# Will this change to a Trainium2 kernel pass its check?

The kernel runs 3 model parts in a row (bertb, ebf, cerebras) on the 8 cores of one Trainium2 chip. It is written with Tile and Bass and kept as a source tree under src/, which a build step joins into one file. The check builds it, runs it in the instruction-level simulator with the race detector on, and compares the outputs with a reference. The source before the change passes.

## The change

~~~diff
--- a/src/bertb/attend.py
+++ b/src/bertb/attend.py
@@ -4,7 +4,7 @@
 from src.common import exchange
 from src.common.mm import accumulate
 from src.common.types import ACT, ALU, AX
-CHUNKS = (("a", 0, 256), ("a", 256, 512), ("a", 768, 512), ("b", 256, 480), ("b", 0, 256))
+CHUNKS = (("a", 1024, 256), ("a", 512, 512), ("b", 256, 480), ("a", 0, 512), ("b", 0, 256))
 KEYS = ((0, 512), (512, 512), (1024, 256))
 N_KEY = T // 128
 N_UNIT = sum(-(-q // 128) for _, _, q in CHUNKS)
@@ -85,9 +85,11 @@
     num, rinv = k.arena.bank(mix_bank(c), 64, nq), t["rinv"][:, 0:nq]
     nc.vector.wait_ge(s.act, n.act + 2 * c + 2)
     if head == "a":
+        if q0 == 0:
+            nc.vector.wait_ge(s.pool, n.pool + 1)
         nc.vector.tensor_tensor(t["mixa"][:, q0 : q0 + nq], num, rinv, ALU.mult).then_inc(att["mv"], 1)
         return
-    dve = n.dve + 2 * (c - 3)
+    dve = n.dve + 2 * (c // 2 - 1)
     for half in range(2):
         nc.vector.tensor_scalar(t["kept"][:, half, 0:nq], rinv, t["par"][0:64, 1 - half : 2 - half], None, ALU.mult).then_inc(s.dve, 1)
     for half in range(2):
@@ -122,7 +124,8 @@
     nc.scalar.preload_act_table_set("natural_log_exp_and_others")
     nc.scalar.wait_ge(s.pe, n.pe)
     nc.vector.wait_ge(s.pe, n.pe)
-    nc.vector.memset(k.t["mixa"][:, T:], 0.0)
+    for edge in (slice(SEG0 - 4, SEG0), slice(T, T + 8)):
+        nc.vector.memset(k.t["mixa"][:, edge], 0.0)
     for c in range(3):
         for piece in PIECES[4 * c : 4 * c + 4]:
             run(k, (score, *piece))
@@ -144,7 +147,7 @@
                 inverse(k, n, c - 1)
                 mix(k, n, c - 1)
             for item in ahead(c, i):
-                if item == (score, 3, 0, 0):
+                if item == (score, 2, 0, 0):
                     nc.tensor.wait_ge(s.dve, n.dve)
                 run(k, item)
             if i == 6 and c + 1 < len(CHUNKS):
@@ -156,21 +159,24 @@
     inverse(k, n, c)
     mix(k, n, c)
     return n._replace(act=n.act + 2 * len(CHUNKS), dve=n.dve + 4)
-def send_a(k, n):
+def send_segs(k, n):
     nc, s, t = k.nc, k.s, k.t
+    nc.gpsimd.wait_ge(s.att["mv"], 2)
+    nc.gpsimd.wait_ge(s.pool, n.pool)
+    segs = windows(t["mixa"], SEG0 - 4, 40).rearrange("p (g r) q -> p g r q", g=3)
+    nc.gpsimd.tensor_copy(t["send"][0:64, :, 64:].rearrange("p r (g q) -> p g r q", g=3), segs).then_inc(s.pool, 1)
     nc.gpsimd.wait_ge(s.att["mv"], 3)
-    nc.gpsimd.wait_ge(s.pool, n.pool)
-    send = t["send"][0:64]
-    nc.gpsimd.tensor_copy(send[:, :, 0:64], t["mixa"][:, 0:SEG0].rearrange("p (r q) -> p r q", r=8)).then_inc(s.pool, 1)
-    segs = windows(t["mixa"], SEG0 - 4, 40).rearrange("p (g r) q -> p g r q", g=3)
-    nc.gpsimd.tensor_copy(send[:, :, 64:].rearrange("p r (g q) -> p g r q", g=3), segs).then_inc(s.pool, 1)
-    nc.gpsimd.wait_ge(s.pool, n.pool + 2)
-    scatter(k, slice(0, 64), "mix0a")
-    return n._replace(pool=n.pool + 2)
-def send_b(k):
-    k.nc.gpsimd.wait_ge(k.s.att["mv"], len(CHUNKS))
-    scatter(k, slice(64, 128), "mix0b")
-def scatter(k, rows, sem):
-    t = k.t
-    exchange.scatter(k, t["recv"][rows, :, 0:LOC], t["send"][rows].rearrange("p r q -> p (r q)"), sem, "R p (S f) -> S p R f")
+    nc.gpsimd.wait_ge(s.pool, n.pool + 1)
+    scatter(k, slice(64, LOC), "mix0a")
+    return n._replace(pool=n.pool + 1)
+def send_rest(k, n):
+    nc, s, t = k.nc, k.s, k.t
+    nc.gpsimd.wait_ge(s.att["mv"], 4)
+    nc.gpsimd.tensor_copy(t["send"][0:64, :, 0:64], t["mixa"][:, 0:SEG0].rearrange("p (r q) -> p r q", r=8)).then_inc(s.pool, 1)
+    nc.gpsimd.wait_ge(s.att["mv"], 5)
+    nc.gpsimd.wait_ge(s.pool, n.pool + 1)
+    scatter(k, slice(0, 64), "mix0b")
+    return n._replace(pool=n.pool + 1)
+def scatter(k, cols, sem):
+    exchange.scatter(k, k.t["recv"][:, :, cols], k.t["send"][:, :, cols], sem, "R p S f -> S p R f")
 
--- a/src/bertb/ffn.py
+++ b/src/bertb/ffn.py
@@ -1,7 +1,7 @@
 from src.bertb.config import LOC, WIDE
 from src.bertb.plan import ATT, B_DOWN, B_O
 from src.common import stream
-from src.common.mm import accumulate, pair, warm
+from src.common.mm import accumulate, pair
 from src.common.types import ACT
 from src.common.vec import column
 COLS = (slice(0, 64), slice(64, WIDE))
@@ -31,11 +31,9 @@
     wo = [k.u[f"bertb_wo{h}"] for h in range(2)]
     for w in wo:
         stream.arrived(nc.tensor, s, w)
-    warm(k, 5, 10)
-    nc.tensor.wait_ge(s.rx["mix0a"], 16)
-    nc.tensor.wait_ge(s.rx["mix0b"], 16)
     nc.tensor.wait_ge(s.pool, n.pool)
     for i in ORDER:
+        nc.tensor.wait_ge(s.rx["mix0b" if i == 0 else "mix0a"], 16)
         for r in range(8):
             for b, ps in enumerate(halves(k, i, 2 * i)):
                 w = wo[r % 2].tensor[:, r // 2, 384 * b : 384 * b + 384]
@@ -66,14 +64,16 @@
             accumulate(nc, ps, [(t["ones"][:, 0:m], bias)], stop=False)
             for c in range(3):
                 accumulate(nc, ps[:, 128 * c : 128 * c + 128], [(t["x1T"][:, 3 * b + c, COLS[i]], t["ident"][:])], start=False, stop=False)
-    for h in range(24):
-        w = k.u[f"bertb_down{h // 6}"]
-        if h % 6 == 0:
-            stream.arrived(nc.tensor, s, w)
-        nc.tensor.wait_ge(s.act, n.act + h + 1)
-        for i in ORDER:
+    for i in ORDER:
+        for h in range(24):
+            w = k.u[f"bertb_down{h // 6}"]
+            if i == ORDER[0]:
+                if h % 6 == 0:
+                    stream.arrived(nc.tensor, s, w)
+                nc.tensor.wait_ge(s.act, n.act + h + 1)
             for b, ps in enumerate(halves(k, i, 4 + 2 * i)):
-                op = accumulate(nc, ps, [(t["hidT"][:, h, COLS[i]], w.tensor[:, h % 6, 384 * b : 384 * b + 384])], start=False, stop=h == 23)
+                part = w.tensor[:, h % 6, 384 * b : 384 * b + 384]
+                op = accumulate(nc, ps, [(t["hidT"][:, h, COLS[i]], part)], start=False, stop=h == 23)
             if h == 23 or (h % 6 == 5 and i == ORDER[1]):
                 op.then_inc(s.pe, 1)
     return n._replace(pe=n.pe + 29, act=n.act + 24)
--- a/src/bertb/plan.py
+++ b/src/bertb/plan.py
@@ -57,6 +57,6 @@
         out.append(Unit(f"bertb_up{b}", [128, 6, 768], by_chunks(src, 3), PE_UP + 6 * b + 6))
     for b in range(4):
         src = down[768 * b : 768 * b + 768, :].rearrange("(k p) n -> p k n", p=128)
-        out.append(Unit(f"bertb_down{b}", [128, 6, D], by_chunks(src, 3), PE_DOWN + b + 1 + b // 3))
+        out.append(Unit(f"bertb_down{b}", [128, 6, D], by_chunks(src, 3), PE_DOWN + b + 2))
     return out
 
--- a/src/schedule.py
+++ b/src/schedule.py
@@ -26,24 +26,26 @@
         t = consts.tensors(arena) | bertb_plan.tensors(arena) | ebf_plan.tensors(arena) | cer_plan.tensors(arena)
         shapes = {"y0": [1280, 768], "y1": [768, 768], "y1_all": [256, 768], "xpad": [264, 768], "pbpad": [12, ebf_plan.PB]}
         dram = {name: nc.dram_tensor(f"{name}_rows", shape, BF16) for name, shape in shapes.items()}
-        pid = nc.sync.partition_id()
-        units = stream.place(arena, bertb_plan.units(ins) + ebf_plan.units(ins, dram["pbpad"], pid) + cer_plan.units(ins, pid))
-        k = Kernel(nc, sems.alloc(tc), t, units, arena, ins, dram)
+        k = Kernel(nc, sems.alloc(tc), t, {}, arena, ins, dram)
         done = {(k.s.done, 1): [dram["y0"][:]], (k.s.done, 2): [dram["y1"][:]], (k.s.done, 3): [t["y2_all0"][:]]}
-        rest = [x[:] for name, x in t.items() if name != "y2_all0"] + [u.tensor[:] for u in units.values()]
-        done[k.s.done, 4] = rest + [arena.psum[:]] + [dram[x][:] for x in ("y1_all", "xpad", "pbpad")]
+        rest = done[k.s.done, 4] = [x[:] for name, x in t.items() if name != "y2_all0"] + [arena.psum[:]]
+        rest += [dram[x][:] for x in ("y1_all", "xpad", "pbpad")]
         with tc.tile_critical(name="stack", done=done):
+            first_loads(k)
+            pid = nc.sync.partition_id()
+            k.u.update(stream.place(arena, bertb_plan.units(ins) + ebf_plan.units(ins, dram["pbpad"], pid) + cer_plan.units(ins, pid)))
+            rest += [u.tensor[:] for u in k.u.values()]
             n = bertb(k, pid)
             n = ebf(k, n, pid)
             cerebras(k, n, pid)
         store(tc, outs, dram, t)
+def first_loads(k):
+    load.first_sync(k)
+    load.first_act(k)
+    consts.load_id(k.nc, k.s, k.t)
 def bertb(k, pid):
     nc, s, t = k.nc, k.s, k.t
-    n = Counts()
-    consts.load_id(nc, s, t)
-    load.first_act(k)
-    load.first_sync(k)
-    n = consts.emit(nc, s, n, t)
+    n = consts.emit(nc, s, Counts(), t)
     load.first_pool(k)
     load.rows_sync(k)
     load.own_sync(k, pid)
@@ -54,8 +56,8 @@
     n = project.frames(k, n)
     n = project.emit(k, n)
     n = attend.emit(k, n)
-    n = attend.send_a(k, n)
-    attend.send_b(k)
+    n = attend.send_segs(k, n)
+    n = attend.send_rest(k, n)
     n = ffn.pads(k, n)
     load.late_sync(k)
     ebf_load.rows(k, n.pool)
@@ -69,7 +71,7 @@
     before_up = n
     ffn.up(k, n)
     n = ffn.down(k, before_up)
-    n = norms.norm_m1(k, n, bertb_plan.PE_END - 1)
+    n = norms.norm_m1(k, n, bertb_plan.PE_DOWN + 1)
     return taps.select(k, n)
 def ebf(k, n, pid):
     n = norm_in.emit(k, n)
~~~

## Review

The change edits the attention chunks and reorders the send of the mixed rows. This reads lines 81 to 160 of src/bertb/attend.py: which waits guard mixa, kept, send and the score banks before the change?

~~~text
$ cat -n src/bertb/attend.py | sed -n '81,160p'
81	    k.nc.scalar.activation(out=rinv, in_=rinv, func=ACT.Exp, scale=-1.0).then_inc(k.s.act, 1)
82	def mix(k, n, c):
83	    nc, s, att, t = k.nc, k.s, k.s.att, k.t
84	    head, q0, nq = CHUNKS[c]
85	    num, rinv = k.arena.bank(mix_bank(c), 64, nq), t["rinv"][:, 0:nq]
86	    nc.vector.wait_ge(s.act, n.act + 2 * c + 2)
87	    if head == "a":
88	        nc.vector.tensor_tensor(t["mixa"][:, q0 : q0 + nq], num, rinv, ALU.mult).then_inc(att["mv"], 1)
89	        return
90	    dve = n.dve + 2 * (c - 3)
91	    for half in range(2):
92	        nc.vector.tensor_scalar(t["kept"][:, half, 0:nq], rinv, t["par"][0:64, 1 - half : 2 - half], None, ALU.mult).then_inc(s.dve, 1)
93	    for half in range(2):
94	        nc.vector.wait_ge(s.dve, dve + 1 + half)
95	        out = t["send"][64:128]
96	        if q0 == 0:
97	            out, by = out[:, :, 32 * half : 32 * half + 32], lambda ap: ap.rearrange("p (r q) -> p r q", r=8)
98	        else:
99	            out = out[:, :, 64:].rearrange("p r (g q) -> p g r q", g=3)[:, :, :, 20 * half : 20 * half + 20]
100	            by = lambda ap: ap.rearrange("p (g r q) -> p g r q", g=3, r=8)
101	        op = nc.vector.tensor_tensor(out, by(num), by(t["kept"][:, half, 0:nq]), ALU.mult)
102	    op.then_inc(att["mv"], 1)
103	PIECES = [(c, u, piece) for c in range(len(CHUNKS)) for u in range(len(units(c))) for piece in range(3)]
104	EARLY = 12
105	def step(j):
106	    return (j - EARLY) * 25 // 30 if j < 42 else 26 + (j - 42) * 3 // 2
107	def ahead(c, i):
108	    out = [(score, *PIECES[j]) for j in range(EARLY, len(PIECES)) if step(j) == N_KEY * c + i]
109	    if i in (5, 6) and c + 1 < len(CHUNKS):
110	        u = len(units(c + 1))
111	        out += [(turn, c + 1, j) for j in range(u) if (j == u - 1) == (i == 6)]
112	    return out
113	def run(k, item):
114	    item[0](k, *item[1:])
115	    if item[0] is score and item[3] == 2:
116	        negate(k, *item[1:3])
117	def emit(k, n):
118	    nc, s = k.nc, k.s
119	    nc.tensor.wait_ge(s.act, n.act)
120	    nc.tensor.wait_ge(s.dve, n.dve)
121	    nc.tensor.wait_ge(s.pool, 12)
122	    nc.scalar.preload_act_table_set("natural_log_exp_and_others")
123	    nc.scalar.wait_ge(s.pe, n.pe)
124	    nc.vector.wait_ge(s.pe, n.pe)
125	    nc.vector.memset(k.t["mixa"][:, T:], 0.0)
126	    for c in range(3):
127	        for piece in PIECES[4 * c : 4 * c + 4]:
128	            run(k, (score, *piece))
129	        project.values(k, n, c)
130	    turn(k, 0, 0)
131	    turn(k, 0, 1)
132	    row_copy(k, 0)
133	    n = project.half_of_b(k, n)
134	    nc.tensor.wait_ge(s.act, n.act + 3)
135	    n = n._replace(pe=n.pe + 3, act=n.act + 3)
136	    for e in range(3):
137	        turned(k, e)
138	    for c in range(len(CHUNKS)):
139	        for i in range(N_KEY):
140	            exponential(k, c, i)
141	            if i == 1 and c:
142	                log_sum(k, n, c - 1)
143	            if i == 3 and c:
144	                inverse(k, n, c - 1)
145	                mix(k, n, c - 1)
146	            for item in ahead(c, i):
147	                if item == (score, 3, 0, 0):
148	                    nc.tensor.wait_ge(s.dve, n.dve)
149	                run(k, item)
150	            if i == 6 and c + 1 < len(CHUNKS):
151	                row_copy(k, c + 1)
152	            product(k, c, i)
153	            if N_KEY * c + i + 3 < N_KEY * len(CHUNKS):
154	                turned(k, N_KEY * c + i + 3)
155	    log_sum(k, n, c)
156	    inverse(k, n, c)
157	    mix(k, n, c)
158	    return n._replace(act=n.act + 2 * len(CHUNKS), dve=n.dve + 4)
159	def send_a(k, n):
160	    nc, s, t = k.nc, k.s, k.t
~~~

The change also edits the schedule around the sends and the norm after down. This reads src/schedule.py: what stands ahead of the sends, and what follows down?

~~~text
$ cat -n src/schedule.py | sed -n '1,80p'
1	from contextlib import ExitStack
2	from src.bertb import attend, ffn, load, norms, output, project
3	from src.bertb import plan as bertb_plan
4	from src.cerebras import attend as cer_attend
5	from src.cerebras import fold
6	from src.cerebras import load as cer_load
7	from src.cerebras import mlp as cer_mlp
8	from src.cerebras import out as cer_out
9	from src.cerebras import output as cer_output
10	from src.cerebras import plan as cer_plan
11	from src.cerebras import project as cer_project
12	from src.common import arena as A
13	from src.common import consts, exchange, sems, stream, vec
14	from src.common.kernel import Kernel
15	from src.common.types import BF16, Counts
16	from src.ebf import attend as ebf_attend
17	from src.ebf import gate, hand, merge, mlp, norm_in, taps
18	from src.ebf import load as ebf_load
19	from src.ebf import output as ebf_output
20	from src.ebf import plan as ebf_plan
21	from src.ebf import project as ebf_project
22	def run(tc, ins, outs):
23	    nc = tc.nc
24	    with ExitStack() as stack:
25	        arena = A.Arena(nc, stack)
26	        t = consts.tensors(arena) | bertb_plan.tensors(arena) | ebf_plan.tensors(arena) | cer_plan.tensors(arena)
27	        shapes = {"y0": [1280, 768], "y1": [768, 768], "y1_all": [256, 768], "xpad": [264, 768], "pbpad": [12, ebf_plan.PB]}
28	        dram = {name: nc.dram_tensor(f"{name}_rows", shape, BF16) for name, shape in shapes.items()}
29	        pid = nc.sync.partition_id()
30	        units = stream.place(arena, bertb_plan.units(ins) + ebf_plan.units(ins, dram["pbpad"], pid) + cer_plan.units(ins, pid))
31	        k = Kernel(nc, sems.alloc(tc), t, units, arena, ins, dram)
32	        done = {(k.s.done, 1): [dram["y0"][:]], (k.s.done, 2): [dram["y1"][:]], (k.s.done, 3): [t["y2_all0"][:]]}
33	        rest = [x[:] for name, x in t.items() if name != "y2_all0"] + [u.tensor[:] for u in units.values()]
34	        done[k.s.done, 4] = rest + [arena.psum[:]] + [dram[x][:] for x in ("y1_all", "xpad", "pbpad")]
35	        with tc.tile_critical(name="stack", done=done):
36	            n = bertb(k, pid)
37	            n = ebf(k, n, pid)
38	            cerebras(k, n, pid)
39	        store(tc, outs, dram, t)
40	def bertb(k, pid):
41	    nc, s, t = k.nc, k.s, k.t
42	    n = Counts()
43	    consts.load_id(nc, s, t)
44	    load.first_act(k)
45	    load.first_sync(k)
46	    n = consts.emit(nc, s, n, t)
47	    load.first_pool(k)
48	    load.rows_sync(k)
49	    load.own_sync(k, pid)
50	    vec.load(nc, s, k.ins, t["vec_rows"])
51	    cer_load.columns(k, pid)
52	    ebf_load.position_bias(k)
53	    stream.load(nc, s, [u for u in k.u.values() if u.after <= bertb_plan.PE_OUT])
54	    n = project.frames(k, n)
55	    n = project.emit(k, n)
56	    n = attend.emit(k, n)
57	    n = attend.send_a(k, n)
58	    attend.send_b(k)
59	    n = ffn.pads(k, n)
60	    load.late_sync(k)
61	    ebf_load.rows(k, n.pool)
62	    ffn.residual(k)
63	    n = vec.transpose(nc, s, n, k.arena, t["vec_rows"], t["ident"], t["vec"], 4)
64	    n = ffn.project(k, n)
65	    stream.load(nc, s, [u for u in k.u.values() if bertb_plan.PE_OUT < u.after <= ebf_plan.PE_ATTEND])
66	    n = norms.norm_a(k, n)
67	    n = taps.gate(k, n)
68	    n = taps.merge(k, n)
69	    before_up = n
70	    ffn.up(k, n)
71	    n = ffn.down(k, before_up)
72	    n = norms.norm_m1(k, n, bertb_plan.PE_END - 1)
73	    return taps.select(k, n)
74	def ebf(k, n, pid):
75	    n = norm_in.emit(k, n)
76	    n = ebf_project.keys(k, n)
77	    n = ebf_project.values(k, n)
78	    ebf_project.send(k, n)
79	    n = taps.prob_rows(k, n)
80	    n = norms.norm_m0(k, n, bertb_plan.PE_END)
~~~

Shapes and places of send, recv and mixa are still unread. This reads src/bertb/plan.py: where do these tiles lie, what shares their bytes, and what are the PE marks?

~~~text
$ cat -n src/bertb/plan.py | sed -n '1,61p'
1	from concourse import bass
2	from src.bertb.config import D, HALF, LOC, T, WIDE
3	from src.common import arena as A
4	from src.common.stream import Unit, by_chunks
5	from src.common.types import BF16, F32
6	PAD = T + 8
7	def tensors(arena):
8	    first = [
9	        ("xs", [128, 10, D], BF16, 0),
10	        ("xT", [128, 6, PAD], BF16, 15360),
11	        ("wkqv", [128, 3, 6, 192], BF16, 30816),
12	        ("ka", [128, T], BF16, 42336),
13	        ("kb", [128, T], BF16, 44896),
14	        ("qa", [128, T], BF16, 47456),
15	        ("qbn", [64, PAD], BF16, 50016),
16	        ("qb", [128, 8 * HALF], BF16, 52608),
17	        ("vab", [128, 10, 2, 128], BF16, 54080),
18	        ("recv", [128, 8, WIDE], BF16, 59200),
19	        ("rows0", [128, 2112], BF16, 62272),
20	        ("own", [120, 2, D], BF16, 67136),
21	        ("gm_bm", [120, 2, D], BF16, 70208),
22	        ("pm", [128, 12], F32, 73280),
23	        ("nm", [128, 16], BF16, 73344),
24	        ("y0a", [128, 384], BF16, 73568),
25	        ("y0b", [120, D], BF16, 75104),
26	    ]
27	    over_xs = [
28	        ("pt", [128, 4, 512], BF16, 0),
29	        ("mixa", [64, PAD], BF16, 4096),
30	        ("send", [128, 8, LOC], BF16, 6688),
31	        ("rinv", [64, 512], F32, 9632),
32	        ("kept", [64, 2, 480], F32, 11680),
33	    ]
34	    ffn = [
35	        ("zhat0", [128, 384], BF16, 15392),
36	        ("zhat1", [120, D], BF16, 16896),
37	        ("x1T", [128, 6, WIDE], BF16, 18432),
38	        ("hidT", [128, 24, WIDE], BF16, 20736),
39	        ("tmp0", [128, 384], F32, 15392),
40	        ("gm_bm0", [128, 2, 384], BF16, 33024),
41	        ("tmp1", [120, D], F32, 29952),
42	    ]
43	    return A.table(arena, A.WORK, A.END, first + over_xs + ffn)
44	PE_PROJECT, PE_ATTEND, PE_VEC, PE_OUT, PE_NORM, PE_UP, PE_DOWN, PE_END = 0, 16, 19, 22, 24, 28, 52, 57
45	ATT = {"sc": 48, "mx": 48, "nm": 16, "rw": 16, "rc": 5, "st": 50, "ex": 50, "av": 50, "mv": 5}
46	B_KQV, B_O, B_DOWN = 0, 576, 1344
47	def units(ins):
48	    wo, up, down = ins["bertb_w_o"], ins["bertb_w_up"], ins["bertb_w_down"]
49	    lo, hi = slice(0, 64), slice(64, 128)
50	    out = []
51	    for h in range(2):
52	        a = bass.AP(wo, 128 * h * D, [[D, 64], [192 * D, 4], [1, D]])
53	        b = bass.AP(wo, 64 * D, [[D, 64], [192 * D, 4], [1, D]])
54	        out.append(Unit(f"bertb_wo{h}", [128, 4, D], [(lo, a), (hi, b)], PE_NORM))
55	    for b in range(4):
56	        src = up[:, 768 * b : 768 * b + 768].rearrange("(k p) n -> p k n", p=128)
57	        out.append(Unit(f"bertb_up{b}", [128, 6, 768], by_chunks(src, 3), PE_UP + 6 * b + 6))
58	    for b in range(4):
59	        src = down[768 * b : 768 * b + 768, :].rearrange("(k p) n -> p k n", p=128)
60	        out.append(Unit(f"bertb_down{b}", [128, 6, D], by_chunks(src, 3), PE_DOWN + b + 1 + b // 3))
61	    return out
~~~

The change edits the project and down functions of ffn.py. This reads src/bertb/ffn.py whole: what does each wait cover, and what are COLS, ORDER and halves?

~~~text
$ cat -n src/bertb/ffn.py | sed -n '1,79p'
1	from src.bertb.config import LOC, WIDE
2	from src.bertb.plan import ATT, B_DOWN, B_O
3	from src.common import stream
4	from src.common.mm import accumulate, pair, warm
5	from src.common.types import ACT
6	from src.common.vec import column
7	COLS = (slice(0, 64), slice(64, WIDE))
8	ORDER = (1, 0)
9	def halves(k, i, bank):
10	    if i:
11	        return [pair(k.arena, bank, 128)[:, b] for b in range(2)]
12	    return [k.arena.bank(bank, 64, 384, row0=64 * b) for b in range(2)]
13	def pads(k, n):
14	    k.nc.gpsimd.memset(k.t["rows1"][:], 0.0).then_inc(k.s.pool, 1)
15	    for name in ("recv", "x1T", "hidT"):
16	        k.nc.gpsimd.memset(k.t[name][:, :, LOC:], 0.0).then_inc(k.s.pool, 1)
17	    return n._replace(pool=n.pool + 4)
18	def residual(k):
19	    nc, s, t = k.nc, k.s, k.t
20	    nc.tensor.wait_ge(s.first["own"], 64)
21	    nc.tensor.wait_ge(s.first["rows0"], 32)
22	    nc.tensor.wait_ge(s.att["mx"], ATT["mx"])
23	    for i in ORDER:
24	        rows, m = ((64, 64), (120, 128))[i]
25	        for b, ps in enumerate(halves(k, i, 2 * i)):
26	            part = slice(384 * b, 384 * b + 384)
27	            accumulate(nc, ps, [(t["ident"][0:rows, 0:m], t["own"][0:rows, i, part])], stop=False)
28	            accumulate(nc, ps, [(t["ones"][:, 0:m], t["rows0"][:, B_O + 384 * b : B_O + 384 * b + 384])], start=False, stop=False)
29	def project(k, n):
30	    nc, s, t = k.nc, k.s, k.t
31	    wo = [k.u[f"bertb_wo{h}"] for h in range(2)]
32	    for w in wo:
33	        stream.arrived(nc.tensor, s, w)
34	    warm(k, 5, 10)
35	    nc.tensor.wait_ge(s.rx["mix0a"], 16)
36	    nc.tensor.wait_ge(s.rx["mix0b"], 16)
37	    nc.tensor.wait_ge(s.pool, n.pool)
38	    for i in ORDER:
39	        for r in range(8):
40	            for b, ps in enumerate(halves(k, i, 2 * i)):
41	                w = wo[r % 2].tensor[:, r // 2, 384 * b : 384 * b + 384]
42	                op = accumulate(nc, ps, [(t["recv"][:, r, COLS[i]], w)], start=False, stop=r == 7)
43	        op.then_inc(s.pe, 1)
44	    return n._replace(pe=n.pe + 2)
45	def up(k, n):
46	    nc, s, t = k.nc, k.s, k.t
47	    nc.tensor.wait_ge(s.dve, n.dve)
48	    nc.tensor.wait_ge(s.act, n.act)
49	    for h in range(24):
50	        w = k.u[f"bertb_up{h // 6}"]
51	        if h % 6 == 0:
52	            stream.arrived(nc.tensor, s, w)
53	        ps, free = k.arena.bank(h % 4, 128, LOC), (s.act, n.act + h - 3) if h >= 4 else None
54	        weights = lambda c: w.tensor[:, c, 128 * (h % 6) : 128 * (h % 6) + 128]
55	        accumulate(nc, ps, [(weights(c), t["x1T"][:, c, 0:LOC]) for c in range(6)], after=free).then_inc(s.pe, 1)
56	        nc.scalar.wait_ge(s.pe, n.pe + h + 1)
57	        bias = t["vec"][:, column("bertb_b_up") + h : column("bertb_b_up") + h + 1]
58	        nc.scalar.activation(out=t["hidT"][:, h, 0:LOC], in_=ps, func=ACT.Gelu_apprx_tanh, bias=bias).then_inc(s.act, 1)
59	    return n._replace(pe=n.pe + 24, act=n.act + 24)
60	def down(k, n):
61	    nc, s, t = k.nc, k.s, k.t
62	    for i in ORDER:
63	        m = (64, 128)[i]
64	        for b, ps in enumerate(halves(k, i, 4 + 2 * i)):
65	            bias = t["rows0"][:, B_DOWN + 384 * b : B_DOWN + 384 * b + 384]
66	            accumulate(nc, ps, [(t["ones"][:, 0:m], bias)], stop=False)
67	            for c in range(3):
68	                accumulate(nc, ps[:, 128 * c : 128 * c + 128], [(t["x1T"][:, 3 * b + c, COLS[i]], t["ident"][:])], start=False, stop=False)
69	    for h in range(24):
70	        w = k.u[f"bertb_down{h // 6}"]
71	        if h % 6 == 0:
72	            stream.arrived(nc.tensor, s, w)
73	        nc.tensor.wait_ge(s.act, n.act + h + 1)
74	        for i in ORDER:
75	            for b, ps in enumerate(halves(k, i, 4 + 2 * i)):
76	                op = accumulate(nc, ps, [(t["hidT"][:, h, COLS[i]], w.tensor[:, h % 6, 384 * b : 384 * b + 384])], start=False, stop=h == 23)
77	            if h == 23 or (h % 6 == 5 and i == ORDER[1]):
78	                op.then_inc(s.pe, 1)
79	    return n._replace(pe=n.pe + 29, act=n.act + 24)
~~~

norm_m1 now waits for PE_DOWN + 1 in place of PE_END - 1. This reads src/bertb/norms.py: which banks do norm_m1 and norm_m0 read, and after which PE counts?

~~~text
$ cat -n src/bertb/norms.py | sed -n '1,80p'
1	from src.bertb.config import EPS
2	from src.common import norm, transpose
3	from src.common.mm import cols, halves, pair, warm
4	from src.common.types import ALU
5	from src.common.vec import column
6	def stats0(k, n, ps, shift):
7	    nc, s, stat = k.nc, k.s, k.t["stat"]
8	    nc.vector.bn_stats(out=stat[:, 0:6], in_=ps).then_inc(s.dve, 1)
9	    nc.vector.wait_ge(s.dve, n.dve + 1)
10	    nc.vector.tensor_copy(stat[0:64, 6:12], stat[64:128, 0:6]).then_inc(s.dve, 1)
11	    nc.vector.wait_ge(s.dve, n.dve + 2)
12	    two = stat[0:64, 0:12].rearrange("p (a b) -> p a b", a=2)
13	    nc.vector.bn_aggr(out=stat[0:64, norm.MEAN : norm.VAR + 1], in_=two).then_inc(s.dve, 1)
14	    norm.rstd(nc, s, n.dve + 3, n.pool, stat, 64, 0, EPS, k.t["par"])
15	    if shift:
16	        norm.shift_op(nc, s, n.pool + 2, stat, 64, 0)
17	    nc.vector.wait_ge(s.pool, n.pool + 2 + shift)
18	    last = norm.SHIFT if shift else norm.RSTD
19	    nc.vector.tensor_copy(stat[64:128, norm.MEAN : last + 1], stat[0:64, norm.MEAN : last + 1]).then_inc(s.dve, 1)
20	def norm_a(k, n):
21	    nc, s, t = k.nc, k.s, k.t
22	    gain, bias = cols(t["vec"], column("bertb_g_a"), 6), cols(t["vec"], column("bertb_b_a"), 6)
23	    x1, x0 = pair(k.arena, 2, 120), k.arena.bank(0, 128, 384)
24	    nc.vector.wait_ge(s.pe, n.pe - 1)
25	    norm.stats(nc, s, n.dve, n.pool, x1, t["stat"], 120, 16, EPS, t["par"], shift=False)
26	    norm.apply(nc, s, n.dve + 3, n.pool + 2, halves(t["zhat1"][:]), x1, t["stat"], 120, 16)
27	    nc.vector.wait_ge(s.pe, n.pe)
28	    stats0(k, n._replace(dve=n.dve + 4, pool=n.pool + 2), x0, True)
29	    nc.scalar.wait_ge(s.dve, n.dve + 8)
30	    norm.normalize(nc, s, t["zhat0"][:], x0, t["stat"], 128, 0)
31	    warm(k, 1, 5)
32	    nc.tensor.wait_ge(s.dve, n.dve + 4)
33	    transpose.to_psum(nc, s, k.arena, t["zhat1"], t["ident"], 120, (4, 5))
34	    outs = [t["x1T"][:, c, 64:184] for c in range(6)]
35	    nc.vector.wait_ge(s.pe, n.pe + 1)
36	    transpose.out_dve(nc, s, k.arena, outs, gain, bias, 120, 4)
37	    nc.scalar.wait_ge(s.pe, n.pe + 2)
38	    transpose.out_act(nc, s, k.arena, outs, gain, bias, 120, 5)
39	    warm(k, 1, 7)
40	    nc.tensor.wait_ge(s.act, n.act + 1)
41	    for c in range(3):
42	        op = nc.tensor.transpose(k.arena.bank16(6 + c // 2, 128, 128, 128 * (c % 2)), t["zhat0"][:, 128 * c : 128 * c + 128], t["ident"][:])
43	        if c:
44	            op.then_inc(s.pe, 1)
45	    for b in range(2):
46	        nc.vector.wait_ge(s.pe, n.pe + 3 + b)
47	        for c in ((0, 1), (2,))[b]:
48	            for half in range(2):
49	                src = k.arena.bank16(6 + b, 128, 64, 128 * (c % 2) + 64 * half)
50	                chunk = c + 3 * half
51	                nc.vector.tensor_scalar(t["x1T"][:, chunk, 0:64], src, gain[chunk], bias[chunk], ALU.mult, ALU.add).then_inc(s.dve, 1)
52	    return n._replace(dve=n.dve + 17, pool=n.pool + 5, act=n.act + 4, pe=n.pe + 4)
53	def norm_m1(k, n, pe):
54	    nc, s, t = k.nc, k.s, k.t
55	    ps = pair(k.arena, 6, 120)
56	    nc.vector.wait_ge(s.first["bcast"], 32)
57	    nc.vector.wait_ge(s.pe, pe)
58	    norm.stats(nc, s, n.dve, n.pool, ps, t["stat"], 120, 16, EPS, t["par"], shift=False)
59	    nc.vector.wait_ge(s.dve, n.dve + 3)
60	    scale(k, n._replace(dve=n.dve + 3, pool=n.pool + 2), halves(t["tmp1"][:]), ps, halves(t["gm_bm"][:, 0, :]), t["stat"][0:120, 16:32])
61	    nc.vector.scalar_tensor_tensor(
62	        t["y0b"][:], t["tmp1"][:], t["stat"][0:120, 16 + norm.RSTD : 17 + norm.RSTD], t["gm_bm"][:, 1, :], ALU.mult, ALU.add
63	    ).then_inc(s.dve, 1)
64	    return n._replace(dve=n.dve + 5, pool=n.pool + 2)
65	def norm_m0(k, n, pe):
66	    nc, s, t = k.nc, k.s, k.t
67	    ps = k.arena.bank(4, 128, 384)
68	    nc.vector.wait_ge(s.first["bcast0"], 64)
69	    nc.vector.wait_ge(s.pe, pe)
70	    stats0(k, n, ps, False)
71	    nc.vector.wait_ge(s.dve, n.dve + 4)
72	    scale(k, n._replace(dve=n.dve + 4, pool=n.pool + 2), t["tmp0"][:], ps, t["gm_bm0"][:, 0, :], t["stat"][:, 0:16])
73	    rstd = t["stat"][:, norm.RSTD : norm.RSTD + 1]
74	    nc.vector.scalar_tensor_tensor(t["y0a"][:], t["tmp0"][:], rstd, t["gm_bm0"][:, 1, :], ALU.mult, ALU.add).then_inc(s.dve, 1)
75	    return n._replace(dve=n.dve + 6, pool=n.pool + 2)
76	def scale(k, n, tmp, ps, gain, stat):
77	    nc, s = k.nc, k.s
78	    nc.vector.scalar_tensor_tensor(tmp, ps, stat[:, norm.MEAN : norm.MEAN + 1], gain, ALU.subtract, ALU.mult).then_inc(s.dve, 1)
79	    nc.vector.wait_ge(s.dve, n.dve + 1)
80	    nc.vector.wait_ge(s.pool, n.pool)
~~~

bertb/plan.py places send at 6688 and hidT at 20736 of WORK; ffn.py and the diff show the second half of down now runs after norm_m1 may start. This reads src/ebf/plan.py: which later tensors lie over hidT, send, or x1T?

~~~text
$ cat -n src/ebf/plan.py | sed -n '1,80p'
1	from concourse import bass
2	from src.bertb import plan as before
3	from src.common import arena as A
4	from src.common.stream import Unit, by_chunks
5	from src.common.types import BF16, F32
6	from src.ebf.config import D, LOC, MID, OWN
7	PE_NORM = before.PE_END
8	PE_KEYS = PE_NORM + 2
9	PE_VALUES = PE_KEYS + 6
10	PE_GATE = PE_VALUES + 2
11	PE_QUERIES = PE_GATE + 26
12	PE_SCALE = PE_QUERIES + 6
13	PE_ATTEND = PE_SCALE + 1
14	PE_PROJECT = PE_ATTEND + 7
15	PE_MERGE = PE_PROJECT + 8
16	PE_NORM_M = PE_MERGE + 4
17	PE_UP = PE_NORM_M + 3
18	PE_DOWN = PE_UP + 12
19	PE_HAND = PE_DOWN + 1
20	PE_END = PE_HAND + 2
21	B_V, B_MERGE, B_DOWN = 0, 768, 1536
22	PB = 1552
23	def tensors(arena):
24	    diagonals = A.table(arena, A.DIAG, A.WORK, [("dg7", [128, 12, 7, 128], BF16, 0), ("dg3", [128, 12, 3, 128], BF16, 21504)])
25	    return diagonals | A.table(
26	        arena, A.WORK, A.END,
27	        [
28	            ("rows1", [128, 2304], BF16, 0),
29	            ("mixn", [128, D], BF16, 4608),
30	            ("mixT1", [128, 6, LOC], BF16, 6144),
31	            ("aT", [128, 12, LOC], BF16, 9632),
32	            ("uT", [128, 12, LOC], BF16, 12512),
33	            ("cT", [128, 12, LOC], BF16, 15392),
34	            ("sq", [128, 12, LOC], BF16, 18272),
35	            ("mean_g", [128, LOC], F32, 21152),
36	            ("var_g", [LOC, 2], F32, 21632),
37	            ("diag_g", [LOC, LOC], F32, 27840),
38	            ("gated", [128, 12, MID], BF16, 22112),
39	            ("pairT", [128, 12, MID], BF16, 24576),
40	            ("mT", [128, 12, 128], BF16, 15392),
41	            ("ones_f", [128, 128], F32, 27328),
42	            ("prob", [128, 2, D], BF16, 29344),
43	            ("probT", [128, 2, 6, 128], BF16, 32416),
44	            ("key_all", [128, 8, 6, OWN], BF16, 35648),
45	            ("value_all", [128, 6, D], BF16, 44864),
46	            ("xhat", [LOC, D], BF16, 54080),
47	            ("haT", [128, 6, LOC], BF16, 55616),
48	            ("hgT", [128, 6, LOC], BF16, 57056),
49	            ("key_own", [128, 6, OWN], BF16, 58496),
50	            ("value_own", [OWN, D], BF16, 59648),
51	            ("qT", [128, 6, 128], BF16, 61184),
52	            ("x2", [OWN, D], BF16, 65792),
53	            ("xhat2", [OWN, D], BF16, 67328),
54	            ("h2T", [128, 6, OWN], BF16, 68864),
55	            ("hid1T", [128, 12, 128], BF16, 18464),
56	            ("y1", [OWN, D], BF16, 61184),
57	            ("hand_all", [128, 8, 6, 32], BF16, 62720),
58	            ("max_sum", [LOC, 24], F32, 28320),
59	            ("sel", [LOC, 128], BF16, 27040),
60	            ("ha_own", [128, 6, 128], BF16, 68672),
61	            ("xhat3", [32, D], BF16, 54080),
62	            ("hand_own", [128, 6, 32], BF16, 58496),
63	        ],
64	    )
65	def units(ins, pbpad, pid):
66	    w = lambda name, c0, c1: ins[f"ebf_w_{name}"][:, c0:c1].rearrange("(k p) n -> p k n", p=128)
67	    rows = lambda name, r0, r1: ins[f"ebf_w_{name}"][r0:r1, :].rearrange("(k p) n -> p k n", p=128)
68	    out = [
69	        Unit("ebf_k", [128, 6, D], by_chunks(w("k", 0, D), 3), PE_VALUES),
70	        Unit("ebf_v", [128, 6, D], by_chunks(w("v", 0, D), 3), PE_GATE),
71	    ]
72	    for b, done in ((2, 6), (3, 12), (0, 19), (1, 26)):
73	        out.append(Unit(f"ebf_in{b}", [128, 6, D], by_chunks(w("in", D * b, D * b + D), 3), PE_GATE + done))
74	    out.append(Unit("ebf_q", [128, 6, D], by_chunks(w("q", 0, D), 3), PE_SCALE))
75	    for b in range(2):
76	        window = lambda q: bass.AP(pbpad, pid * -32 + (736 - 256 * (2 - q) + 6 * b * PB), [[1, 40], [PB, 6], [1, D]])
77	        parts = [(slice(40 * q, 40 * q + 40), window(q)) for q in range(3)]
78	        out.append(Unit(f"ebf_bias{b}", [LOC, 6, D], parts[0:2], PE_ATTEND + 2 + 4 * b, parts[2]))
79	    for b in range(2):
80	        out.append(Unit(f"ebf_out{b}", [128, 6, D], by_chunks(rows("out", D * b, D * b + D), 3), PE_PROJECT))
~~~

norms.py showed norm_m1 on banks 6 and 7 and norm_m0 on bank 4. This reads src/ebf/taps.py, whose select follows norm_m1: what do select, gate and prob_rows read and write, and after which waits?

~~~text
$ cat -n src/ebf/taps.py | sed -n '1,39p'
1	from src.common.types import ALU
2	from src.common.vec import column
3	from src.ebf.config import LOC, OWN, own
4	def gate(k, n):
5	    k.nc.gpsimd.wait_ge(k.s.dve, n.dve)
6	    k.nc.gpsimd.wait_ge(k.s.pool, n.pool)
7	    b_q = k.t["vec"][:, column("ebf_b_q") : column("ebf_b_q") + 6]
8	    k.nc.gpsimd.tensor_scalar(b_q, b_q, 0.125, None, ALU.mult).then_inc(k.s.pool, 1)
9	    diagonals(k, "dg7", column("ebf_taps"), 7)
10	    return n._replace(pool=n.pool + 13)
11	def merge(k, n):
12	    mid = k.t["vec"][:, column("ebf_merge_taps") + 12 : column("ebf_merge_taps") + 24]
13	    k.nc.gpsimd.tensor_scalar(mid, mid, 1.0, None, ALU.add).then_inc(k.s.pool, 1)
14	    k.nc.gpsimd.wait_ge(k.s.pool, n.pool + 1)
15	    diagonals(k, "dg3", column("ebf_merge_taps"), 3)
16	    return n._replace(pool=n.pool + 13)
17	def select(k, n):
18	    k.nc.gpsimd.memset(k.t["ones_f"][:], 1.0).then_inc(k.s.pool, 1)
19	    for name, first in (("sel", OWN), ("ha_own", OWN), ("qT", LOC)):
20	        k.nc.gpsimd.memset(k.t[name][..., first:], 0.0).then_inc(k.s.pool, 1)
21	    k.nc.gpsimd.wait_ge(k.s.pool, n.pool + 4)
22	    k.nc.gpsimd.tensor_copy(k.t["sel"][:, 0:OWN].rearrange("p (g q) -> p g q", g=3), own(k.t["ident"][0:LOC, 0:LOC])).then_inc(k.s.pool, 1)
23	    return n._replace(pool=n.pool + 5)
24	def prob_rows(k, n):
25	    k.nc.gpsimd.wait_ge(k.s.pool, n.pool)
26	    k.nc.gpsimd.memset(k.t["prob"][96:128], 0.0).then_inc(k.s.pool, 1)
27	    k.nc.gpsimd.wait_ge(k.s.pool, n.pool + 1)
28	    return n._replace(pool=n.pool + 1)
29	def late_pads(k, n):
30	    k.nc.gpsimd.wait_ge(k.s.dve, n.dve)
31	    for name in ("mT", "hid1T"):
32	        k.nc.gpsimd.memset(k.t[name][:, :, OWN:], 0.0).then_inc(k.s.pool, 1)
33	    return n._replace(pool=n.pool + 2)
34	def diagonals(k, out, first, taps):
35	    t, shape = k.t, [128, taps, 128]
36	    for c in range(12):
37	        tap = t["vec"][:, first + c : first + c + 12 * (taps - 1) + 1 : 12]
38	        eye = t["ident"][:].unsqueeze(1).broadcast_to(shape)
39	        k.nc.gpsimd.tensor_tensor(t[out][:, c], eye, tap.unsqueeze(2).broadcast_to(shape), ALU.mult).then_inc(k.s.pool, 1)
~~~

A hazard stands out: in taps.py select fills ones_f and sel without a PE wait, and ebf/plan.py places both at 27328 and 27040, inside hidT. This greps src/bertb/config.py: what are WIDE, LOC, OWN, SEG0 and T?

~~~text
$ grep -rnE = src/bertb/config.py
1:T = 1280
2:D = 768
3:HID = 3072
4:N_CORE = 8
5:HEAD = 64
6:HALO = 4
7:OWN = 32
8:WIN = OWN + 2 * HALO
9:SEGS = 3
10:SEG0 = 512
11:LOC = 64 + SEGS * WIN
12:TILES = ((0, 64), (64, 120))
13:WIDE = 64 + 128
14:HALF = LOC // 2
15:EPS = 1e-5
~~~

select uses OWN and LOC of the ebf configuration. This greps src/ebf/config.py: what are the values of LOC and OWN there, and what does own select?

~~~text
$ grep -rnE '=|def|return' src/ebf/config.py
1:D = 768
2:HEADS = 12
3:HEAD = 64
4:WIN = 40
5:LOC = 3 * WIN
6:NEAR = 34
7:MID = 3 * NEAR
8:OWN = 96
9:CH = 1536
10:TAPS = 7
11:EPS = 1e-5
12:def near(ap):
13:    return ap.rearrange("p (g q) -> p g q", g=3)[:, :, 3:37]
14:def own(ap):
15:    return ap.rearrange("p (g q) -> p g q", g=3)[:, :, 4:36]
~~~

norm_m1 calls norm.stats before select in program order. This reads src/common/norm.py: which steps run on gpsimd, what do they wait for, and does any wait cover the second half of down on PE?

~~~text
$ cat -n src/common/norm.py | sed -n '1,30p'
1	from src.common.types import ACT, ALU
2	MEAN, VAR, RSTD, SHIFT = 12, 13, 14, 15
3	REGION = 16
4	def stats(nc, s, dve, pool, x, stat, m, base, eps, par, shift=True):
5	    st = stat[0:m, base : base + 12].rearrange("p (a b) -> p a b", a=2)
6	    for i in range(2):
7	        nc.vector.bn_stats(out=st[:, i, :], in_=x[:, i, :]).then_inc(s.dve, 1)
8	    nc.vector.wait_ge(s.dve, dve + 2)
9	    nc.vector.bn_aggr(out=stat[0:m, base + MEAN : base + VAR + 1], in_=st).then_inc(s.dve, 1)
10	    rstd(nc, s, dve + 3, pool, stat, m, base, eps, par)
11	    if shift:
12	        shift_op(nc, s, pool + 2, stat, m, base)
13	def rstd(nc, s, dve, pool, stat, m, base, eps, par):
14	    col = lambda c: stat[0:m, base + c : base + c + 1]
15	    nc.gpsimd.wait_ge(s.dve, dve)
16	    nc.gpsimd.tensor_scalar(col(VAR), col(VAR), eps, None, ALU.add).then_inc(s.pool, 1)
17	    nc.gpsimd.wait_ge(s.pool, pool + 1)
18	    nc.gpsimd.tensor_tensor(col(RSTD), col(VAR), par[0:m, 4:5], ALU.pow).then_inc(s.pool, 1)
19	def shift_op(nc, s, pool, stat, m, base):
20	    col = lambda c: stat[0:m, base + c : base + c + 1]
21	    nc.gpsimd.wait_ge(s.pool, pool)
22	    nc.gpsimd.tensor_scalar(col(SHIFT), col(MEAN), col(RSTD), -1.0, ALU.mult, ALU.mult).then_inc(s.pool, 1)
23	def apply(nc, s, dve, pool, out, x, stat, m, base):
24	    col = lambda c: stat[0:m, base + c : base + c + 1]
25	    nc.vector.wait_ge(s.dve, dve)
26	    nc.vector.wait_ge(s.pool, pool)
27	    nc.vector.tensor_scalar(out, x, col(MEAN), col(RSTD), ALU.subtract, ALU.mult).then_inc(s.dve, 1)
28	def normalize(nc, s, out, x, stat, m, base):
29	    col = lambda c: stat[0:m, base + c : base + c + 1]
30	    nc.scalar.activation(out=out, in_=x, func=ACT.Identity, bias=col(SHIFT), scale=col(RSTD)).then_inc(s.act, 1)
~~~

WIDE is 192, OWN 96, and norm.py lets gpsimd wait for s.dve and s.pool but not for s.pe, so ones_f can be filled before down ends. This greps src/ for gpsimd waits on s.pe: could one of them stand between norm_m1 and select and order the fill after down?

~~~text
$ grep -rnE 'gpsimd\.wait_ge|gpsimd\.memset' src
src/ebf/output.py:4:    k.nc.gpsimd.wait_ge(k.s.dve, n.dve)
src/ebf/output.py:5:    k.nc.gpsimd.wait_ge(k.s.act, n.act)
src/ebf/hand.py:7:    nc.gpsimd.wait_ge(s.tx, 96)
src/ebf/hand.py:8:    nc.gpsimd.wait_ge(s.dve, n.dve)
src/ebf/hand.py:9:    nc.gpsimd.wait_ge(s.act, n.act)
src/ebf/hand.py:25:    nc.gpsimd.wait_ge(s.dve, n.dve + 1)
src/ebf/project.py:46:    nc.gpsimd.wait_ge(s.tx, 32)
src/ebf/project.py:48:        nc.gpsimd.wait_ge(s.dve, n.dve - 3 + i)
src/ebf/project.py:49:        nc.gpsimd.wait_ge(s.act, n.act - 3 + 2 * i)
src/ebf/project.py:53:    nc.gpsimd.wait_ge(s.dve, n.dve)
src/ebf/project.py:54:    nc.gpsimd.wait_ge(s.act, n.act)
src/ebf/gate.py:52:    nc.gpsimd.wait_ge(s.dve, n.dve + 4)
src/ebf/taps.py:5:    k.nc.gpsimd.wait_ge(k.s.dve, n.dve)
src/ebf/taps.py:6:    k.nc.gpsimd.wait_ge(k.s.pool, n.pool)
src/ebf/taps.py:14:    k.nc.gpsimd.wait_ge(k.s.pool, n.pool + 1)
src/ebf/taps.py:18:    k.nc.gpsimd.memset(k.t["ones_f"][:], 1.0).then_inc(k.s.pool, 1)
src/ebf/taps.py:20:        k.nc.gpsimd.memset(k.t[name][..., first:], 0.0).then_inc(k.s.pool, 1)
src/ebf/taps.py:21:    k.nc.gpsimd.wait_ge(k.s.pool, n.pool + 4)
src/ebf/taps.py:25:    k.nc.gpsimd.wait_ge(k.s.pool, n.pool)
src/ebf/taps.py:26:    k.nc.gpsimd.memset(k.t["prob"][96:128], 0.0).then_inc(k.s.pool, 1)
src/ebf/taps.py:27:    k.nc.gpsimd.wait_ge(k.s.pool, n.pool + 1)
src/ebf/taps.py:30:    k.nc.gpsimd.wait_ge(k.s.dve, n.dve)
src/ebf/taps.py:32:        k.nc.gpsimd.memset(k.t[name][:, :, OWN:], 0.0).then_inc(k.s.pool, 1)
src/common/norm.py:15:    nc.gpsimd.wait_ge(s.dve, dve)
src/common/norm.py:17:    nc.gpsimd.wait_ge(s.pool, pool + 1)
src/common/norm.py:21:    nc.gpsimd.wait_ge(s.pool, pool)
src/common/consts.py:27:    nc.gpsimd.memset(t["ident"][:], 0.0).then_inc(s.pool, 1)
src/common/consts.py:28:    nc.gpsimd.memset(t["flip"][:], 0.0).then_inc(s.pool, 1)
src/common/consts.py:29:    nc.gpsimd.wait_ge(s.pool, n.pool + 2)
src/common/exchange.py:22:            k.nc.gpsimd.wait_ge(k.s.rx[sem], count * sum(engines(r) for r in range(N_CORE)))
src/common/exchange.py:26:        k.nc.gpsimd.wait_ge(k.s.sent, engines(arm.logical % N_CORE) * sends)
src/common/exchange.py:27:    k.nc.gpsimd.wait_ge(k.s.tx, ARRIVED * broadcasts)
src/cerebras/output.py:4:    k.nc.gpsimd.wait_ge(k.s.dve, n.dve)
src/cerebras/output.py:5:    k.nc.gpsimd.wait_ge(k.s.act, n.act)
src/cerebras/mlp.py:69:        nc.gpsimd.wait_ge(s.dve, n.dve + 2 * i + 2)
src/cerebras/mlp.py:70:        nc.gpsimd.wait_ge(s.act, n.act + 2 * i + 2)
src/cerebras/attend.py:37:        nc.gpsimd.wait_ge(s.dve, n.dve + dve)
src/cerebras/load.py:13:    k.nc.gpsimd.wait_ge(k.s.dve, n.dve)
src/cerebras/load.py:14:    k.nc.gpsimd.memset(k.t["rows2"][:], 0.0).then_inc(k.s.pool, 1)
src/cerebras/load.py:25:    nc.gpsimd.memset(mask[:, 0:2, :], 0.0).then_inc(s.pool, 1)
(56 lines in all)
~~~

The printed 40 of 56 gpsimd matches show no wait on s.pe, and none stands between norm_m1 and select in the lines read. What does the check report on the fills of ones_f and sel?

## Verdict

1. The change edits CHUNKS, splits the sends by columns, runs down once per half, lets norm_m1 start at PE_DOWN + 1 and issues the first loads earlier.
2. Attention: score 2,0,0 waits for n.dve. The segment copy waits for mv 2; the mix of chunk 3 waits for pool + 1 before it overwrites mixa 508:512. This is closed by attend.py and the diff. The zero halo at 508:512 is likely masked later; the mask was not read.
3. Sends: the copies wait for mv 2 and 4, the scatters for mv 3 and 5, and project waits for both arrivals. The encoder's acceptance of the new scatter slices was not read: open, small weight.
4. The risk that weighs most: taps.py lines 18 to 20 fill ones_f and sel on gpsimd, ordered after down only through norm_m1 (norm.py line 15). Before, count 56 left just hidT h=23 for half 0: 20736 + 23*384 = 29568, clear of both tiles.
5. Now count 53 means only half 1 is done. PE still reads hidT columns 0:64 for each h: h=17 at 20736 + 17*384 = 27264 to 27392, h=18 at 27648 to 27776. ones_f spans 27328 to 27328 + 512 = 27840, so both are hit; the sel fill (27040 + 192 = 27232 to 27296) hits h=17.
6. No wait in the lines read orders these fills after the PE reads, so a data race fires.

Forecast: data race.

## The check

~~~text
tile_stack_bertb_ebf_cerebras.py: 43 modules, 2054 lines
E   concourse.bass_interp.WorkerRaceCondition: Worker process crashed during simulation: 1 (exit code 1), 2 (exit code 1), 3 (exit code 1), 4 (exit code 1), 5 (exit code 1), 6 (exit code 1), 7 (exit code 1), 8 (exit code 1)
E   Worker 1 raised bass_rust.RaceCondition: Single-core race (core 0)
E   READ(timed_kernel/hidT_129) without proper synchronization with prior op WRITE(timed_kernel/ones_f_148) which is Pool instruction #61, but this READ is only synchronized with Pool instructions through #32.
E   Prior Instruction I-1759 :  PL Memset out=[dt.float32@timed_kernel/ones_f_148_set:[[128, 128], [1, 128]]] mode=Const constant=1065353216  update:S[pool]++1 layer=timed_kernel
E   Current Instruction I-1730 :  PE Matmult out=[dt.float32@psum_set+2048:[[4096, 64], [1, 384]]] in=[dt.bfloat16@timed_kernel/bertb_down2_217_set+3840:[[4608, 128], [1, 384]], dt.bfloat16@timed_kernel/hidT_129_set+3264:[[4608, 128], [1, 64]]] start_tensor_calc=False stop_tensor_calc=False tile_size=(128, 64) tile_position=(0, 0)  layer=timed_kernel
E   Prior WRITE AP: PhysicalAccessPattern(ap=[[128, 128], [1, 128]], offset=0, dtype=dt.float32, dynamic_ap_info=None, memref='timed_kernel/ones_f_148', memsetref='timed_kernel/ones_f_148_set', shape_register=None, bass_ap=None)
E   Current READ AP: PhysicalAccessPattern(ap=[[4608, 128], [1, 64]], offset=3264, dtype=dt.bfloat16, dynamic_ap_info=None, memref='timed_kernel/hidT_129', memsetref='timed_kernel/hidT_129_set', shape_register=None, bass_ap=None)
E   Shadow view of prior WRITE:1050
E   Shadow view of current READ:1068
E   Prior Instruction Traceback:
E     File "test_sim_stack_bertb_ebf_cerebras.py", line 1161, in test_tile_stack_bertb_ebf_cerebras
E       _rtest()
E     File "test_sim_stack_bertb_ebf_cerebras.py", line 867, in test_tile_stack_bertb_ebf_cerebras
E       _ret = tile_stack_bertb_ebf_cerebras_kernel(tc, ins, outs)
E     File "src/main.py:15, in tile_stack_bertb_ebf_cerebras_kernel
E       schedule__run(tc, ins, outs)
E     File "src/schedule.py:38, in schedule__run
E       n = schedule__bertb(k, pid)
E     File "src/schedule.py:75, in schedule__bertb
E       return ebf_taps__select(k, n)
E     File "src/ebf/taps.py:18, in ebf_taps__select
E       k.nc.gpsimd.memset(k.t["ones_f"][:], 1.0).then_inc(k.s.pool, 1)
E   Current Instruction Traceback:
E     File "test_sim_stack_bertb_ebf_cerebras.py", line 1161, in test_tile_stack_bertb_ebf_cerebras
E       _rtest()
E     File "test_sim_stack_bertb_ebf_cerebras.py", line 867, in test_tile_stack_bertb_ebf_cerebras
E       _ret = tile_stack_bertb_ebf_cerebras_kernel(tc, ins, outs)
E     File "src/main.py:15, in tile_stack_bertb_ebf_cerebras_kernel
E       schedule__run(tc, ins, outs)
E     File "src/schedule.py:38, in schedule__run
E       n = schedule__bertb(k, pid)
E     File "src/schedule.py:73, in schedule__bertb
E       n = bertb_ffn__down(k, before_up)
E     File "src/bertb/ffn.py:76, in bertb_ffn__down
E       op = common_mm__accumulate(nc, ps, [(t["hidT"][:, h, bertb_ffn__COLS[i]], part)], start=False, stop=h == 23)
E     File "src/common/mm.py:3, in common_mm__accumulate
E       op = nc.tensor.matmul(out, lhsT, rhs, start=start and i == 0, stop=stop and i == len(pairs) - 1)
E   caused by RuntimeError: in instruction I-1730: OpDebugInfo(OpDebugInfoData { op_name: None, tensorizer_id: None, filename: Some("tile_stack_bertb_ebf_cerebras.py"), lineno: Some(218), bass_funcname: Some("common_mm__accumulate"), kernel_name: Some("test_tile_stack_bertb_ebf_cerebras:timed_kernel"), 
E   (The other workers' errors are in this exception's `raised`, and on stderr.)
1 failed
~~~

## Finding the cause

The run reported the race of the ones_f fill in taps.py line 18 with the hidT read in down, as traced. This reads lines 60 to 110 of the changed src/schedule.py: which steps follow select, and do they chain the pool count?

~~~text
$ cat -n src/schedule.py | sed -n '60,110p'
60	    n = attend.send_rest(k, n)
61	    n = ffn.pads(k, n)
62	    load.late_sync(k)
63	    ebf_load.rows(k, n.pool)
64	    ffn.residual(k)
65	    n = vec.transpose(nc, s, n, k.arena, t["vec_rows"], t["ident"], t["vec"], 4)
66	    n = ffn.project(k, n)
67	    stream.load(nc, s, [u for u in k.u.values() if bertb_plan.PE_OUT < u.after <= ebf_plan.PE_ATTEND])
68	    n = norms.norm_a(k, n)
69	    n = taps.gate(k, n)
70	    n = taps.merge(k, n)
71	    before_up = n
72	    ffn.up(k, n)
73	    n = ffn.down(k, before_up)
74	    n = norms.norm_m1(k, n, bertb_plan.PE_DOWN + 1)
75	    return taps.select(k, n)
76	def ebf(k, n, pid):
77	    n = norm_in.emit(k, n)
78	    n = ebf_project.keys(k, n)
79	    n = ebf_project.values(k, n)
80	    ebf_project.send(k, n)
81	    n = taps.prob_rows(k, n)
82	    n = norms.norm_m0(k, n, bertb_plan.PE_END)
83	    output.send(k, n)
84	    n = gate.up(k, n)
85	    n = ebf_project.queries(k, n)
86	    queries = n
87	    n = gate.scale(k, n)
88	    ebf_attend.begin(k, queries._replace(pe=n.pe))
89	    n = gate.gains(k, n)
90	    n = taps.late_pads(k, n)
91	    n = ebf_attend.emit(k, n)
92	    n = cer_load.zero(k, n)
93	    cer_load.rows(k, n, pid)
94	    stream.load(k.nc, k.s, [u for u in k.u.values() if u.after > ebf_plan.PE_ATTEND])
95	    n = merge.project(k, n)
96	    n = merge.emit(k, n)
97	    n = fold.bias_column(k, n)
98	    n = mlp.norm_m(k, n)
99	    normed = n.dve
100	    n = fold.keys_queries(k, n, 3)
101	    n = mlp.turn(k, n, normed)
102	    before_up = n
103	    mlp.up(k, n, n.dve)
104	    n = fold.weights(k, n, "kq", ebf_plan.PE_NORM_M + 1)
105	    n = mlp.down(k, before_up._replace(dve=n.dve))
106	    n = hand.norm_rows(k, n)
107	    normed = n.dve
108	    n = fold.values(k, n, 1)
109	    n = hand.send(k, n, normed)
110	    n = fold.weights(k, n, "v", ebf_plan.PE_HAND + 1)
~~~

The race message names ones_f alone, while sel and others are filled beside it. This greps src/ebf for uses of these four tiles and of the pool count: would a later place for select leave a reader ahead of its fill?

~~~text
$ grep -rnE '"ones_f"|"sel"|"ha_own"|"qT"|s\.pool|n\.pool|_NORM\b' src/ebf
src/ebf/norm_in.py:9:    norm.stats(nc, s, n.dve, n.pool, halves(x), t["stat"], LOC, 16, EPS, t["par"], shift=False)
src/ebf/norm_in.py:10:    norm.apply(nc, s, n.dve + 3, n.pool + 2, t["xhat"][:], x, t["stat"], LOC, 16)
src/ebf/norm_in.py:21:    return n._replace(dve=n.dve + 10, pool=n.pool + 2, act=n.act + 6, pe=n.pe + 2)
src/ebf/hand.py:13:    norm.stats(nc, s, n.dve, n.pool, halves(x), t["stat"], m, 0, EPS, t["par"], shift=False)
src/ebf/hand.py:14:    norm.apply(nc, s, n.dve + 3, n.pool + 2, t["xhat3"][:], x, t["stat"], m, 0)
src/ebf/hand.py:15:    return n._replace(dve=n.dve + 4, pool=n.pool + 2)
src/ebf/mlp.py:11:    norm.stats(nc, s, n.dve, n.pool, x, t["stat"], OWN, 0, EPS, t["par"], shift=False)
src/ebf/mlp.py:12:    norm.apply(nc, s, n.dve + 3, n.pool + 2, halves(t["xhat2"][:]), x, t["stat"], OWN, 0)
src/ebf/mlp.py:15:    return n._replace(dve=n.dve + 4, pool=n.pool + 2, act=n.act + 1)
src/ebf/project.py:31:    nc.vector.tensor_copy(t["ha_own"][:, :, 0:OWN].rearrange("p c (g q) -> p c g q", g=3), t["haT"][:].rearrange("p c (g q) -> p c g q", g=3)[:, :, :, 4:36]).then_inc(s.dve, 1)
src/ebf/project.py:33:    nc.tensor.wait_ge(s.pool, n.pool)
src/ebf/project.py:38:        accumulate(nc, ps, [(t["ha_own"][:, c, :], w.tensor[:, c, part]) for c in range(6)], start=False).then_inc(s.pe, 1)
src/ebf/project.py:67:        nc.scalar.activation(out=t["qT"][:, m, 0:LOC], in_=ps, func=ACT.Identity, bias=bias[m], scale=0.125).then_inc(s.act, 1)
src/ebf/merge.py:48:        accumulate(nc, ps, [(t["sel"][:], t["y0b"][:, part])], stop=False)
src/ebf/merge.py:62:    nc.tensor.wait_ge(s.pool, n.pool)
src/ebf/gate.py:29:    return n._replace(pe=n.pe + 26, act=n.act + 24, dve=n.dve + 5, pool=n.pool + 1)
src/ebf/gate.py:53:    nc.gpsimd.tensor_tensor(t["var_g"][:, 1:2], t["var_g"][:, 0:1], t["par"][0:LOC, 4:5], ALU.pow).then_inc(s.pool, 1)
src/ebf/gate.py:54:    nc.vector.wait_ge(s.pool, n.pool + 1)
src/ebf/gate.py:60:    accumulate(nc, rstd, [(t["ones_f"][0:LOC, :], t["diag_g"][:])]).then_inc(s.pe, 1)
src/ebf/plan.py:7:PE_NORM = before.PE_END
src/ebf/plan.py:8:PE_KEYS = PE_NORM + 2
src/ebf/plan.py:41:            ("ones_f", [128, 128], F32, 27328),
src/ebf/plan.py:51:            ("qT", [128, 6, 128], BF16, 61184),
src/ebf/plan.py:59:            ("sel", [LOC, 128], BF16, 27040),
src/ebf/plan.py:60:            ("ha_own", [128, 6, 128], BF16, 68672),
src/ebf/taps.py:6:    k.nc.gpsimd.wait_ge(k.s.pool, n.pool)
src/ebf/taps.py:8:    k.nc.gpsimd.tensor_scalar(b_q, b_q, 0.125, None, ALU.mult).then_inc(k.s.pool, 1)
src/ebf/taps.py:10:    return n._replace(pool=n.pool + 13)
src/ebf/taps.py:13:    k.nc.gpsimd.tensor_scalar(mid, mid, 1.0, None, ALU.add).then_inc(k.s.pool, 1)
src/ebf/taps.py:14:    k.nc.gpsimd.wait_ge(k.s.pool, n.pool + 1)
src/ebf/taps.py:16:    return n._replace(pool=n.pool + 13)
src/ebf/taps.py:18:    k.nc.gpsimd.memset(k.t["ones_f"][:], 1.0).then_inc(k.s.pool, 1)
src/ebf/taps.py:19:    for name, first in (("sel", OWN), ("ha_own", OWN), ("qT", LOC)):
src/ebf/taps.py:20:        k.nc.gpsimd.memset(k.t[name][..., first:], 0.0).then_inc(k.s.pool, 1)
src/ebf/taps.py:21:    k.nc.gpsimd.wait_ge(k.s.pool, n.pool + 4)
src/ebf/taps.py:22:    k.nc.gpsimd.tensor_copy(k.t["sel"][:, 0:OWN].rearrange("p (g q) -> p g q", g=3), own(k.t["ident"][0:LOC, 0:LOC])).then_inc(k.s.pool, 1)
src/ebf/taps.py:23:    return n._replace(pool=n.pool + 5)
src/ebf/taps.py:25:    k.nc.gpsimd.wait_ge(k.s.pool, n.pool)
src/ebf/taps.py:26:    k.nc.gpsimd.memset(k.t["prob"][96:128], 0.0).then_inc(k.s.pool, 1)
src/ebf/taps.py:27:    k.nc.gpsimd.wait_ge(k.s.pool, n.pool + 1)
(47 lines in all)
~~~

The printed lines show the pool count passed from step to step, and project.py line 33 as the first wait for ha_own after norm_in in this order; gate.py line 60 and merge.py line 48 read ones_f and sel later. Does the check pass with select behind norm_in and a wait for the end of down?

The message names the gpsimd fill of ones_f (taps.py line 18) and the read of hidT at element 3264 = 17*192 in ffn.py line 76, the tile h=17 of half 0. ones_f lies over hidT. schedule.py line 74 now lets norm_m1 start at PE_DOWN + 1, the end of half 1 in the new loop order of down; its rstd on gpsimd frees select, while the 48 matmuls of half 0 (24 values of h, two column halves each) can still be ahead on PE. The former wait, PE_END - 1 = 56, left only h=23, clear of both tiles. The cure lets select wait for s.pe at PE_NORM, which is the end of down, and puts it after norm_in, so that the gpsimd steps of norm_m1 and norm_in still run during half 0. The pool counts follow through n.

~~~diff
--- a/src/ebf/taps.py
+++ b/src/ebf/taps.py
@@ -1,6 +1,7 @@
 from src.common.types import ALU
 from src.common.vec import column
 from src.ebf.config import LOC, OWN, own
+from src.ebf.plan import PE_NORM
 def gate(k, n):
     k.nc.gpsimd.wait_ge(k.s.dve, n.dve)
     k.nc.gpsimd.wait_ge(k.s.pool, n.pool)
@@ -15,6 +16,7 @@
     diagonals(k, "dg3", column("ebf_merge_taps"), 3)
     return n._replace(pool=n.pool + 13)
 def select(k, n):
+    k.nc.gpsimd.wait_ge(k.s.pe, PE_NORM)
     k.nc.gpsimd.memset(k.t["ones_f"][:], 1.0).then_inc(k.s.pool, 1)
     for name, first in (("sel", OWN), ("ha_own", OWN), ("qT", LOC)):
         k.nc.gpsimd.memset(k.t[name][..., first:], 0.0).then_inc(k.s.pool, 1)
--- a/src/schedule.py
+++ b/src/schedule.py
@@ -71,10 +71,10 @@
     before_up = n
     ffn.up(k, n)
     n = ffn.down(k, before_up)
-    n = norms.norm_m1(k, n, bertb_plan.PE_DOWN + 1)
-    return taps.select(k, n)
+    return norms.norm_m1(k, n, bertb_plan.PE_DOWN + 1)
 def ebf(k, n, pid):
     n = norm_in.emit(k, n)
+    n = taps.select(k, n)
     n = ebf_project.keys(k, n)
     n = ebf_project.values(k, n)
     ebf_project.send(k, n)
~~~

The race between ones_f and hidT should be gone and the check should pass: the fills start after count 57 on s.pe, while the two norms keep their early start. The scatter rules and the halo mask were not read.

~~~text
tile_stack_bertb_ebf_cerebras.py: 43 modules, 2056 lines
Relative error of output 0 in the simulator: 3.541e-03
Relative error of output 1 in the simulator: 5.658e-03
Relative error of output 2 in the simulator: 6.468e-03
1 passed
~~~

The fix was run again with one part left out at a time (lines of the changed kernel):
- src/ebf/taps.py:4: needed; without it: E   NameError: name 'PE_NORM' is not defined
- src/ebf/taps.py:18: needed; without it: E   concourse.bass_interp.WorkerRaceCondition: Worker process crashed during simulation: 1 (exit code 1), 2 (exit code 1), 3 (exit code 1), 4 (exit code 1), 5 (exit code 1), 6 (exit code 1), 7 (exit c
- src/schedule.py:74: not needed, the check passes without it.
- src/schedule.py:78: not needed, the check passes without it.

What is left of the fix, which passes:

~~~diff
--- a/src/ebf/taps.py
+++ b/src/ebf/taps.py
@@ -1,6 +1,7 @@
 from src.common.types import ALU
 from src.common.vec import column
 from src.ebf.config import LOC, OWN, own
+from src.ebf.plan import PE_NORM
 def gate(k, n):
     k.nc.gpsimd.wait_ge(k.s.dve, n.dve)
     k.nc.gpsimd.wait_ge(k.s.pool, n.pool)
@@ -15,6 +16,7 @@
     diagonals(k, "dg3", column("ebf_merge_taps"), 3)
     return n._replace(pool=n.pool + 13)
 def select(k, n):
+    k.nc.gpsimd.wait_ge(k.s.pe, PE_NORM)
     k.nc.gpsimd.memset(k.t["ones_f"][:], 1.0).then_inc(k.s.pool, 1)
     for name, first in (("sel", OWN), ("ha_own", OWN), ("qT", LOC)):
         k.nc.gpsimd.memset(k.t[name][..., first:], 0.0).then_inc(k.s.pool, 1)
~~~

## Why

In src/ebf/plan.py, ones_f lies at 27328 of WORK, inside hidT (src/bertb/plan.py, from 20736). The changed down in src/bertb/ffn.py finishes half 1 first, and the vector engine in norm_m1 waits for s.pe only to PE_DOWN + 1 = 53. Its rstd on gpsimd then leads to select in src/ebf/taps.py, which fills ones_f while half 0 may still have to read hidT. The RaceCondition names this fill and the hidT read at element 3264 = 17*192. With a gpsimd wait for PE_NORM = 57 ahead of the fill the check passed, also with select left in its place. The runs do not isolate the fill of sel.

Here, filling ones_f raced when ordered after count 53 with overlapping hidT reads still possible, and held after 56 in the old loop order and after 57 in the new one.

Read before the verdict: src/bertb/attend.py:81-160, src/schedule.py:1-80, src/bertb/plan.py:1-61, src/bertb/ffn.py:1-79, src/bertb/norms.py:1-80, src/ebf/plan.py:1-80, src/ebf/taps.py:1-39, src/common/norm.py:1-30.
